# Will this change to a Trainium2 kernel pass its check?

The kernel runs 3 model parts in a row (electra, cnx2, lstm) on the 8 cores of one Trainium2 chip. It is written with Tile and Bass and kept as a source tree under src/, which a build step joins into one file. The check builds it, runs it in the instruction-level simulator with the race detector on, and compares the outputs with a reference. The source before the change passes.

## The change

~~~diff
--- a/src/cnx2/conv.py
+++ b/src/cnx2/conv.py
@@ -34,9 +34,9 @@
     norms.stats(k, rows, OWN, EPS, st, mv)
     norms.apply_halves(k, [n[:, :HALF], n[:, HALF:]], rows, OWN, mv)
     norms.turned(k, (2, 3), n, 4, OWN, COLS[b].cols(k, "g"), COLS[b].cols(k, "b"), hT)
-def run(k, b, port):
+def run(k, b):
     banks = conv(k, b)
     spin(k, 4, 8)
     norm(k, b, banks)
-    port.gather(k.sb(f"c{b}_hT")[:], "R p t c -> S p R t c")
+    k.x.gather(f"hTa{b}", k.sb(f"c{b}_hT")[:], "R p t c -> S p R t c")
 
--- a/src/cnx2/down.py
+++ b/src/cnx2/down.py
@@ -4,7 +4,7 @@
 from src.cnx2.config import CT, FM, HALO, OWN, T
 from src.cnx2.plan import COLS
 LEAD = 3
-def run(k, b, port, loads):
+def run(k, b, loads):
     ys, z = k.sb(f"c{b}_ys"), k.sb(f"c{b}_z")
     loads(k.stream.gate(behind=z[:, 0, :1]))
     banks = [k.ps(t, [P, T], F32, "down") for t in range(CT)]
@@ -21,7 +21,7 @@
             halos(k, s, ys)
         s.finished("pe", z, k.sb(f"c{b}_wdown"), k.sb(f"c{b}_sums"), k.sb("ones_f"))
         s.finished("dve", *banks, total, ys, k.sb(f"c{b}_plain"), k.sb(f"c{b}_grn"), k.sb(f"c{b}_li"), COLS[b].tile(k))
-    port.scatter(ys[:].rearrange("p s t c -> p s (t c)"), "R p S c -> S p R c")
+    k.x.scatter(f"yr{b}", ys[:].rearrange("p s t c -> p s (t c)"), "R p S c -> S p R c")
 def mean(k, b, s, total):
     nc, g, li, sums = k.nc, k.sb(f"c{b}_grn"), k.sb(f"c{b}_li"), k.sb(f"c{b}_sums")
     small, v = g[:, 3, :], nc.vector
--- a/src/cnx2/plan.py
+++ b/src/cnx2/plan.py
@@ -20,7 +20,7 @@
         Span(c + "res", (P, CT, cols), F32, "e_out" if b == 0 else "c0_sum", c + "sum"),
         Span(c + "n", (OWN, D), BF16, c + "conv", c + "conv"),
         Span(c + "hT", (P, CT, OWN), BF16, c + "conv", c + "up"),
-        Span(c + "hTa", (P, CORES, CT, OWN), BF16, "e_ffn" if b == 0 else "c0_down", c + "up"),
+        Span(c + "hTa", (P, CORES, CT, OWN), BF16, "begin", c + "up"),
         Span(c + "hid", (P, FM, T), BF16, c + "up", c + "down"),
         Span(c + "sq", (P, T), BF16, c + "up", c + "up"),
         Span(c + "z", (P, FM, T), BF16, c + "up", c + "down"),
@@ -28,9 +28,9 @@
         Span(c + "li", (P, CT), F32, c + "down", c + "down"),
         Span(c + "grn", (P, 4, FM), F32, c + "up", c + "down"),
         Span(c + "sum1", (1, 1), F32, c + "up", c + "down"),
-        Span(c + "sums", (1, CORES, 1), F32, c + "conv", c + "down"),
+        Span(c + "sums", (1, CORES, 1), F32, "begin", c + "down"),
         Span(c + "ys", (P, CORES, CT, cols), BF16, c + "conv", c + "sum"),
-        Span(c + "yr", (P, CORES, CT * cols), BF16, c + "conv", c + "sum"),
+        Span(c + "yr", (P, CORES, CT * cols), BF16, "begin", c + "sum"),
         Span(c + "st", (OWN, 2, 6), F32, c + "conv", c + "conv"),
         Span(c + "mv", (OWN, 4), F32, c + "conv", c + "conv"),
         *COLS[b].spans,
--- a/src/cnx2/up.py
+++ b/src/cnx2/up.py
@@ -3,8 +3,8 @@
 from src.common.types import ACT, ALU, CORES, F32, P
 from src.cnx2.config import CT, EPS, FF, FM, T
 from src.cnx2.plan import COLS
-def run(k, b, port, loads):
-    nc, h, hid = k.nc, k.sb(f"c{b}_hTa"), k.sb(f"c{b}_hid")
+def run(k, b, loads):
+    h, hid = k.sb(f"c{b}_hTa"), k.sb(f"c{b}_hid")
     loads(k.stream.gate(behind=h[:, 0, 0, :1]))
     wide = [k.ps(3 + m, [P, T], F32, "up") for m in range(FM)]
     plain = [k.ps((0, 1, 2, 7)[t], [P, T], F32, "plain") for t in range(4)]
@@ -22,7 +22,7 @@
         s.finished("dve", hid, k.sb(f"c{b}_z"), k.sb(f"c{b}_sq"), k.sb(f"c{b}_grn"))
         s.finished("pool", k.sb("half"))
         s.finished("one", total, k.sb(f"c{b}_sum1"))
-    port.gather(k.sb(f"c{b}_sum1")[:], "R o c -> S o R c")
+    k.x.gather(f"sums{b}", k.sb(f"c{b}_sum1")[:], "R o c -> S o R c")
 def widen(k, b, s, m, ps):
     nc, w, h, hid, g, sq = k.nc, *(k.sb(f"c{b}_{x}") for x in ("wup", "hTa", "hid", "grn", "sq"))
     last = group(k, ps[:, :], [(w[:, t, m * P : (m + 1) * P], h[:, :, t, :]) for t in range(CT)])
--- a/src/common/exchange.py
+++ b/src/common/exchange.py
@@ -3,44 +3,38 @@
 from concourse.replica_groups import get_cc_xor_peer_info
 from src.common.types import CORES, GROUP
 ARMS = 256
-class Port:
-    def __init__(self, c, dst):
-        self.c, self.dst = c, dst
-    def gather(self, src, pattern, **sizes):
-        self._send(src, repeat=pattern, sizes=sizes or None)
-    def scatter(self, src, pattern, **sizes):
-        self._send(src, rearrange=pattern, sizes=sizes or None)
-    def _send(self, src, **word):
-        inc = self.c.remote_dma_broadcast_einops(self.dst, src, remote_sem=self.c.sems[0], **word)
-        self.c.wait_inc(self.c.sems[0], inc, acquire=[self.dst])
-class Exchange:
-    def __init__(self, k):
-        self.k = k
-    @contextmanager
-    def open(self, dst, stream=None):
-        with self.k.tc.collective(replica_groups=GROUP, shared_outs=[dst], sems=1, stream=stream) as c:
-            yield Port(c, dst)
-    @contextmanager
-    def open_rank0(self, slots, stream="out", behind=None):
-        wholes, tc = [whole for whole, _ in slots], self.k.tc
+class Entry:
+    def __init__(self, k, c, buffers):
+        self.k, self.c = k, c
+        self.at = {name: (dst, sem) for (name, dst), sem in zip(buffers.items(), c.sems)}
+    def gather(self, name, src, pattern, **sizes):
+        self._send(name, src, repeat=pattern, sizes=sizes or None)
+    def scatter(self, name, src, pattern, **sizes):
+        self._send(name, src, rearrange=pattern, sizes=sizes or None)
+    def _send(self, name, src, **word):
+        dst, sem = self.at[name]
+        inc = self.c.remote_dma_broadcast_einops(dst, src, remote_sem=sem, **word)
+        self.c.wait_inc(sem, inc, acquire=[dst])
+    def to_rank0(self, name, slot, src, behind=None):
+        (dst, sem), pool = self.at[name], self.k.nc.gpsimd
         if behind is not None:
-            self.k.nc.gpsimd.tensor_copy(self.k.sb("scrap")[:1, :1], behind)
-        with tc.collective(replica_groups=GROUP, shared_outs=wholes, sems=1, stream=stream) as c:
-            def send(sources):
-                for arm in tc.SwitchCoreId([mybir.EngineType.Pool], n=ARMS):
-                    rank = arm.logical % CORES
-                    if rank:
-                        to = peer(arm, rank)
-                        for (_, slot), src in zip(slots, sources):
-                            c.remote_dma(
-                                slot(rank), src, remote_sem=c.sems[0],
-                                pid=to.peer_pid, routing_id=to.peer_routing_id, dma_engine_mask=to.peer_dma_mask,
-                            )
-                    else:
-                        c.wait_entry_barrier(synchronizes=wholes)
-                        queues = sum(peer(arm, r, sender=r).peer_dma_mask.bit_count() for r in range(1, CORES))
-                        c.wait_inc(c.sems[0], queues * len(slots), acquire=wholes)
-            yield send
+            pool.tensor_copy(self.k.sb("scrap")[:1, :1], behind)
+        for arm in self.k.tc.SwitchCoreId([mybir.EngineType.Pool], n=ARMS):
+            rank = arm.logical % CORES
+            if rank:
+                to = peer(arm, rank)
+                self.c.remote_dma(
+                    slot(rank), src, remote_sem=sem,
+                    pid=to.peer_pid, routing_id=to.peer_routing_id, dma_engine_mask=to.peer_dma_mask,
+                )
+            else:
+                queues = sum(peer(arm, r, sender=r).peer_dma_mask.bit_count() for r in range(1, CORES))
+                self.c.wait_inc(sem, queues, acquire=[dst])
 def peer(arm, xor, sender=0):
     return get_cc_xor_peer_info(arm.logical ^ sender, xor, node_id_4=arm.node_id_4)
+@contextmanager
+def entry(k, buffers):
+    with k.tc.collective(replica_groups=GROUP, shared_outs=list(buffers.values()), sems=len(buffers)) as c:
+        k.x = Entry(k, c, buffers)
+        yield
 
--- a/src/common/kernel.py
+++ b/src/common/kernel.py
@@ -1,12 +1,11 @@
 from src.common.arena import Arena
-from src.common.exchange import Exchange
 from src.common.stream import Stream
 class Kernel:
     def __init__(self, tc, ins, outs, stack, spans):
         self.tc, self.nc, self.ins, self.outs = tc, tc.nc, ins, outs
         self.arena = Arena(tc, stack, spans)
         self.stream = Stream(self)
-        self.exchange = Exchange(self)
+        self.x = None
         self._pid, self.flags = None, {}
     @property
     def pid(self):
--- a/src/electra/output.py
+++ b/src/electra/output.py
@@ -11,8 +11,7 @@
     clear_slots(k, k.sb("e_y")[:, 1:, :])
 def send(k, behind):
     y, n = k.sb("e_y"), HEAD + HALO + OWN
-    with k.exchange.open_rank0([(y[:n], lambda r: y[:n, r, :])], behind=behind) as send:
-        send([y[:n, 0, :]])
+    k.x.to_rank0("y0", lambda r: y[:n, r, :], y[:n, 0, :], behind)
 def store(k):
     y, n, out = k.sb("e_y"), HEAD + HALO + OWN, k.outs[0]
     k.nc.sync.dma_start(out=out[:FIRST, :].rearrange("(r p) n -> p r n", p=HEAD), in_=y[:HEAD])
--- a/src/electra/plan.py
+++ b/src/electra/plan.py
@@ -19,7 +19,7 @@
     Span("e_soft", (P, NT, 4), F32, "e_attn", "e_attn"),
     Span("e_oT", (E, T + HALO), BF16, "begin", "e_attn"),
     Span("e_mix", (E, CORES, NR), BF16, "e_attn", "e_proj"),
-    Span("e_mixT", (P, KT, NR), BF16, "e_attn", "e_proj"),
+    Span("e_mixT", (P, KT, NR), BF16, "begin", "e_proj"),
     Span("e_res", (NR, D), BF16, "begin", "e_proj"),
     Span("e_wo", (P, KT, D), BF16, "begin", "e_proj"),
     Span("e_orow", (1, 2 * D), BF16, "begin", "e_ffn"),
--- a/src/electra/proj.py
+++ b/src/electra/proj.py
@@ -32,5 +32,5 @@
 def project(k, sums):
     for c in range(KT):
         sums.add(k.sb("e_mixT")[:, c, :], k.sb("e_wo")[:, c, :], stop=c == KT - 1)
-    norm_transposed(k, sums, "g_a", "b_a", k.sb("e_x1T"), (2, 3, 4), (8, 4))
+    norm_transposed(k, sums, "g_a", "b_a", k.sb("e_x1T"), (2, 3, 4), (8, 2))
 
--- a/src/lstm/mlp.py
+++ b/src/lstm/mlp.py
@@ -1,7 +1,7 @@
 from src.common.matmul import copy, group
 from src.common.types import ACT, F32, P
 from src.lstm.config import FM, H, HT, Q, ROWS
-from src.lstm.plan import COLS, of, stream
+from src.lstm.plan import COLS, of
 def up(k, c, tiles=range(FM)):
     n, hid = of(k, c, "nTa"), of(k, c, "hid")
     for m in tiles:
@@ -15,11 +15,6 @@
         ps = k.ps((7, 4, 5)[n], [P, 512], F32, "mdown")
         group(k, ps[:], [(hid[:, m, :], k.sb(f"l_wmdown{m}")[:, cols]) for m in range(FM)])
         copy(k, ys[:, cols], ps[:], act=n % 2)
-def scatter(k, c, port):
-    port.scatter(of(k, c, "ys")[:], "R (S q) n -> S (R q) n", q=Q)
-def down(k, c, port):
-    partial(k, c)
-    scatter(k, c, port)
-def open_down(k, c):
-    return k.exchange.open(of(k, c, "yr")[:], stream=stream(c))
+def scatter(k, c):
+    k.x.scatter(f"yr{c}", of(k, c, "ys")[:], "R (S q) n -> S (R q) n", q=Q)
 
--- a/src/lstm/norm.py
+++ b/src/lstm/norm.py
@@ -1,18 +1,14 @@
 from src.common import norms
 from src.common.types import BF16
 from src.lstm.config import EPS, HS, HT, Q, ZP
-from src.lstm.plan import COLS, of, stream
+from src.lstm.plan import COLS, of
 def normalize(k, c):
     zr, n, mv = of(k, c, "zr"), of(k, c, "n"), of(k, c, "mv")
     norms.finish(k, zr[:, :, ZP:], Q, EPS, mv)
     norms.apply(k, n[:].rearrange("p (r n) -> p r n", n=HS), zr[:, :, :ZP].bitcast(BF16), Q, mv)
 def turned(k, c):
     norms.turned(k, (5, 6), of(k, c, "n"), HT - 2, Q, COLS.cols(k, "g_m"), COLS.cols(k, "b_m"), of(k, c, "nT"))
-def gather(k, c, port):
-    port.gather(of(k, c, "nT")[:], "R p t c -> S p R t c")
-def turn(k, c, port):
+def turn(k, c):
     turned(k, c)
-    gather(k, c, port)
-def open_turn(k, c):
-    return k.exchange.open(of(k, c, "nTa")[:], stream=stream(c))
+    k.x.gather(f"nTa{c}", of(k, c, "nT")[:], "R p t c -> S p R t c")
 
--- a/src/lstm/output.py
+++ b/src/lstm/output.py
@@ -23,9 +23,11 @@
     close_rows(k, c, open_rows(k, c))
 def clear(k):
     clear_slots(k, k.sb("l_y")[:])
-def open_send(k, parts, stream, behind=None):
-    y = k.sb("l_y")[:, parts.start : parts.stop, :]
-    return k.exchange.open_rank0([(y, lambda r: y[r * Q : (r + 1) * Q])], stream, behind), y[:Q]
+def memory(k, parts):
+    return k.sb("l_y")[:, parts.start : parts.stop, :]
+def send(k, name, parts, behind=None):
+    y = memory(k, parts)
+    k.x.to_rank0(name, lambda r: y[r * Q : (r + 1) * Q], y[:Q], behind)
 def store(k, c):
     k.nc.sync.dma_start(out=k.outs[2][c * ROWS : (c + 1) * ROWS, :], in_=k.sb("l_y")[:, c, :])
 
--- a/src/lstm/plan.py
+++ b/src/lstm/plan.py
@@ -11,17 +11,15 @@
     l = f"l{c}_"
     return [
         Span(l + "z", (ROWS, ZW), F32, "l_recur", "l_out"),
-        Span(l + "zr", (Q, CORES, ZW), F32, "l_recur", "l_out"),
+        Span(l + "zr", (Q, CORES, ZW), F32, "l_begin", "l_out"),
         Span(l + "mv", (Q, 4), F32, "l_recur", "l_out"),
         Span(l + "n", (Q, H), BF16, "l_recur", "l_out"),
         Span(l + "nT", (P, HT, Q), BF16, "l_recur", "l_out"),
-        Span(l + "nTa", (P, CORES, HT, Q), BF16, "l_recur", "l_out"),
+        Span(l + "nTa", (P, CORES, HT, Q), BF16, "l_begin", "l_out"),
         Span(l + "hid", (P, FM, ROWS), BF16, "l_recur", "l_out"),
         Span(l + "ys", (ROWS, H), BF16, "l_recur", "l_out"),
-        Span(l + "yr", (ROWS, H), BF16, "l_recur", "l_out"),
+        Span(l + "yr", (ROWS, H), BF16, "l_begin", "l_out"),
     ]
-def stream(c):
-    return f"rows{c % SETS}"
 def of(k, c, name):
     return k.sb(f"l{c % SETS}_{name}")
 SPANS = [
@@ -37,9 +35,9 @@
     Span("l_iota", (P, CT, HS), F32, "c0_up", "c1_up"),
     Span("l_sel", (P, CT, HS), BF16, "c1_up", "l_out"),
     Span("l_c", (P, CU), F32, "l_begin", "l_recur"),
-    Span("l_xg", (P, CORES, CT, POS), BF16, "c1_down", "l_recur"),
+    Span("l_xg", (P, CORES, CT, POS), BF16, "begin", "l_recur"),
     Span("l_xT", (P, CT, T), BF16, "l_begin", "l_out"),
-    Span("l_h", (P, STEPS + 1, KR, B), BF16, "c1_sum", "l_out"),
+    Span("l_h", (P, STEPS + 1, KR, B), BF16, "l_begin", "l_out"),
     *[Span(f"l_s{i}", (P, GATES, CU), F32, "l_begin", "l_recur") for i in range(2)],
     *[Span(f"l_t{i}", (P, 3, CU), F32, "l_begin", "l_recur") for i in range(2)],
     *[Span(f"l_hb{i}", (P, CU), BF16, "l_begin", "l_recur") for i in range(2)],
@@ -53,6 +51,10 @@
     *COLS.spans,
     *[s for c in range(SETS) for s in part_spans(c)],
 ]
+def buffers(k):
+    slots = {f"h{s}": k.sb("l_h")[:, s + 1].rearrange("p (a j) b -> p a (j b)", j=CH) for s in range(STEPS)}
+    parts = {f"{name}{c}": of(k, c, name)[:] for c in range(PARTS) for name in ("zr", "nTa", "yr")}
+    return slots | parts
 def specs(all8):
     return {
         "lstm_w_o": (None, all8),
--- a/src/lstm/proj.py
+++ b/src/lstm/proj.py
@@ -1,6 +1,6 @@
 from src.common.types import BF16, F32, P
 from src.lstm.config import B, CT, HS, KR, PART, Q, ZP
-from src.lstm.plan import of, stream
+from src.lstm.plan import of
 class Sums:
     def __init__(self, k, c):
         self.k, self.c = k, c
@@ -22,8 +22,7 @@
     z = of(k, c, "z")
     k.nc.vector.bn_stats(z[:, ZP:], ps[:])
     k.nc.scalar.copy(z[:, :ZP].bitcast(BF16), ps[:])
-    with k.exchange.open(of(k, c, "zr")[:], stream=stream(c)) as port:
-        port.scatter(z[:], "R (S q) n -> S q R n", q=Q)
+    k.x.scatter(f"zr{c}", z[:], "R (S q) n -> S q R n", q=Q)
 def open_part(k, c):
     sums = Sums(k, c)
     sums.inputs()
--- a/src/lstm/recur.py
+++ b/src/lstm/recur.py
@@ -1,6 +1,6 @@
 from src.common.warm import spin
 from src.lstm.cell import update
-from src.lstm.config import B, CH, CU, STEPS
+from src.lstm.config import B, CU, STEPS
 from src.lstm.gates import Gates
 REST = 4
 AHEAD = 6
@@ -10,21 +10,19 @@
     gates.state(stop=False)
     return gates
 def run(k, now, arrived, between):
-    h, x = k.sb("l_h"), k.sb("l_xT")
+    x = k.sb("l_xT")
     for step in range(STEPS):
-        slot = h[:, step + 1].rearrange("p (a j) b -> p a (j b)", j=CH)
-        with k.exchange.open(slot, stream="state") as port:
-            now.state() if step else now.inputs(stop=True)
-            arrived(step)
-            then = None
-            if step + 1 < STEPS:
-                rows = slice((step + 1) * B, (step + 2) * B)
-                then = Gates(k, step + 1, lambda t, rows=rows: x[:, t, rows])
-            hs = update(k, step, now.ps, lambda: then and then.inputs(AHEAD))
-            port.gather(hs[:], "R (p a) c -> S (R p) a c", a=CU // 16)
-            if then:
-                then.inputs()
-            now = then
+        now.state() if step else now.inputs(stop=True)
+        arrived(step)
+        then = None
+        if step + 1 < STEPS:
+            rows = slice((step + 1) * B, (step + 2) * B)
+            then = Gates(k, step + 1, lambda t, rows=rows: x[:, t, rows])
+        hs = update(k, step, now.ps, lambda: then and then.inputs(AHEAD))
+        k.x.gather(f"h{step}", hs[:], "R (p a) c -> S (R p) a c", a=CU // 16)
+        if then:
+            then.inputs()
+        now = then
         between(step)
         spin(k, 7, REST)
 
--- a/src/lstm/tail.py
+++ b/src/lstm/tail.py
@@ -8,9 +8,6 @@
         self.sums[c] = proj.open_part(self.k, c)
     def close_proj(self, c):
         proj.close_part(self.k, c, self.sums.pop(c))
-    def turn(self, c):
-        with norm.open_turn(self.k, c) as port:
-            norm.turn(self.k, c, port)
     def arrived(self, step):
         if 0 < step <= c_output.TILES:
             c_output.store(self.k, step - 1, self.k.stream.gate())
@@ -26,7 +23,7 @@
             norm.normalize(k, 0)
             self.open_proj(1)
         elif step == 6:
-            self.turn(0)
+            norm.turn(k, 0)
         elif step == 7:
             mlp.up(k, 0, (0, 1))
         elif step == 8:
@@ -36,9 +33,8 @@
             norm.normalize(k, 1)
             mlp.partial(k, 0)
         elif step == 10:
-            with mlp.open_down(k, 0) as port:
-                mlp.scatter(k, 0, port)
-            self.turn(1)
+            mlp.scatter(k, 0)
+            norm.turn(k, 1)
             self.open_proj(2)
         elif step == 11:
             mlp.up(k, 1)
@@ -46,27 +42,20 @@
         k = self.k
         self.close_proj(2)
         mlp.partial(k, 1)
-        with mlp.open_down(k, 1) as port:
-            mlp.scatter(k, 1, port)
+        mlp.scatter(k, 1)
         output.rows(k, 0)
-        with norm.open_turn(k, 2) as port:
-            norm.normalize(k, 2)
-            norm.turn(k, 2, port)
+        norm.normalize(k, 2)
+        norm.turn(k, 2)
         output.rows(k, 1)
-        opened, src = output.open_send(k, range(2), "out0", behind=plan.of(k, 2, "nTa")[:1, 0, 0, :1])
-        with opened as send:
-            send([src])
-        with mlp.open_down(k, 2) as port:
-            mlp.up(k, 2)
-            mlp.partial(k, 2)
-            mlp.scatter(k, 2, port)
+        output.send(k, "y01", range(2), behind=plan.of(k, 2, "nTa")[:1, 0, 0, :1])
+        mlp.up(k, 2)
+        mlp.partial(k, 2)
+        mlp.scatter(k, 2)
         output.store(k, 0)
         output.store(k, 1)
         banks = output.open_rows(k, 2)
-        opened, src = output.open_send(k, range(2, 3), "out1")
-        with opened as send:
-            spin(k, 2, 8)
-            output.close_rows(k, 2, banks)
-            send([src])
+        spin(k, 2, 8)
+        output.close_rows(k, 2, banks)
+        output.send(k, "y2", range(2, 3))
         output.store(k, 2)
 
--- a/src/schedule.py
+++ b/src/schedule.py
@@ -1,6 +1,7 @@
 from concourse import mybir
 from src.cnx2 import conv, down, plan as c_plan, taps, total, up
 from src.common import consts
+from src.common.exchange import entry
 from src.common.types import ACT, ALL
 from src.common.warm import idle, spin
 from src.electra import attention, ffn, output as e_output, plan as e_plan, proj, qkv
@@ -10,32 +11,35 @@
     return {**e_plan.specs(ALL), **c_plan.specs(ALL), **l_plan.specs(ALL)}
 def spans():
     return [*consts.SPANS, *e_plan.SPANS, *c_plan.SPANS, *l_plan.SPANS]
-def electra(k):
+def buffers(k):
+    blocks = {f"{name}{b}": k.sb(f"c{b}_{name}")[:] for b in range(2) for name in ("hTa", "sums", "yr")}
+    return {"mixT": k.sb("e_mixT")[:], **blocks, "y0": k.sb("e_y")[:], "xg": k.sb("l_xg")[:]}
+def start(k):
     e_plan.load_first(k)
     consts.build(k)
     begin.pick(k)
+    e_output.clear(k)
+def electra(k):
     e_plan.load_rest(k)
     for b in range(2):
         c_plan.load_params(k, b)
     c_plan.load_mask(k)
     attention.prepare(k)
     e_plan.load_residual(k)
-    e_output.clear(k)
     spin(k, 7, 7)
     k.stage("e_qkv")
     qkv.transpose_x(k)
     spin(k, 7, 3)
     qkv.project(k)
     k.stage("e_attn")
-    with k.exchange.open(k.sb("e_mixT")[:]) as port:
-        attention.attend(k)
-        port.scatter(k.sb("e_mix")[:], "R (p a) S c -> S (R p) a c", a=4)
+    attention.attend(k)
+    k.x.scatter("mixT", k.sb("e_mix")[:], "R (p a) S c -> S (R p) a c", a=4)
     k.nc.scalar.preload_act_table(ACT.Gelu_apprx_tanh)
     k.stage("e_proj")
     e_plan.COLS.build(k, 6)
     ps = proj.open_sums(k)
     c_plan.COLS[0].build(k, 7)
-    spin(k, 5, 12)
+    spin(k, 5, 9)
     proj.project(k, ps)
     k.stage("e_ffn")
     gate = k.stream.gate()
@@ -63,37 +67,35 @@
     ),
 }
 def block(k, b):
-    ex, loads = k.exchange.open, {name: lambda g, f=f: f[b](k, g) for name, f in LOADS.items()}
-    with ex(k.sb(f"c{b}_hTa")[:]) as port:
-        k.stage(f"c{b}_conv")
-        loads["begin"](k.stream.gate())
-        if b == 0:
-            down.prepare(k)
-        conv.run(k, b, port)
+    loads, name = {n: lambda g, f=f: f[b](k, g) for n, f in LOADS.items()}, "l_wback" if b else "l_win"
+    k.stage(f"c{b}_conv")
+    loads["begin"](k.stream.gate())
+    if b == 0:
+        down.prepare(k)
+    conv.run(k, b)
     if b == 0:
         c_plan.COLS[1].build(k, 6)
         e_output.rows(k)
         conv.residual(k)
         taps.bias(k, 1)
         taps.build(k, 1, range(4))
-    name = "l_wback" if b else "l_win"
     place.place_six(k, name, 0, 3 if b else 4)
-    idle(k, 7, 4)
-    with ex(k.sb(f"c{b}_sums")[:]) as port:
-        k.stage(f"c{b}_up")
-        up.run(k, b, port, loads["up"])
+    idle(k, 7, 5)
+    k.stage(f"c{b}_up")
+    up.run(k, b, loads["up"])
     if b:
         begin.select(k)
         e_output.store(k)
     else:
         begin.count(k)
-    with ex(k.sb(f"c{b}_yr")[:]) as port:
-        k.stage(f"c{b}_down")
-        down.run(k, b, port, loads["down"])
+    k.stage(f"c{b}_down")
+    down.run(k, b, loads["down"])
     if b == 0:
         taps.build(k, 1, range(4, 6))
     place.place_six(k, name, 6, 3 if b else 4)
     place.double(k, [f"{name}{t}" for t in range(12)])
+    if b:
+        l_output.clear(k)
     idle(k, 7, 5)
 def cnx2(k):
     block(k, 0)
@@ -101,15 +103,12 @@
     e_output.send(k, k.sb("c0_yr")[:1, 0, :1])
     total.first(k)
     block(k, 1)
-    with k.exchange.open(k.sb("l_xg")[:]) as port:
-        k.stage("c1_sum")
-        total.last(k)
-        port.gather(k.sb("c_yT")[:], "R p t c -> S p R t c")
+    k.stage("c1_sum")
+    total.last(k)
+    k.x.gather("xg", k.sb("c_yT")[:], "R p t c -> S p R t c")
 def lstm(k):
-    k.stage("l_begin")
     place.place(k, "l_bin", act=False)
     place.double(k, ["l_bin"])
-    l_output.clear(k)
     begin.first_state(k)
     l_plan.COLS.build(k, 7)
     k.stage("l_recur")
@@ -123,7 +122,11 @@
 def run(k):
     e = mybir.EngineType
     with k.tc.manual_schedule(engines={e.PE, e.Activation, e.DVE, e.Pool, e.SP}):
-        electra(k)
-        cnx2(k)
-        lstm(k)
+        start(k)
+        with entry(k, buffers(k)):
+            electra(k)
+            cnx2(k)
+        k.stage("l_begin")
+        with entry(k, l_plan.buffers(k) | {"y01": l_output.memory(k, range(2)), "y2": l_output.memory(k, range(2, 3))}):
+            lstm(k)
 
~~~

## Review

The diff replaces one collective per exchange with two long ones whose entries follow start(k) and k.stage("l_begin") in src/schedule.py. The hunks of that file come first. Which writes come ahead of the first entry, what order do stages and clears have in the unchanged source, and which functions hold the shared buffers?

~~~text
$ cat -n src/schedule.py | sed -n '1,80p'
1	from concourse import mybir
2	from src.cnx2 import conv, down, plan as c_plan, taps, total, up
3	from src.common import consts
4	from src.common.types import ACT, ALL
5	from src.common.warm import idle, spin
6	from src.electra import attention, ffn, output as e_output, plan as e_plan, proj, qkv
7	from src.lstm import begin, output as l_output, place, plan as l_plan, recur
8	from src.lstm.tail import Tail
9	def specs():
10	    return {**e_plan.specs(ALL), **c_plan.specs(ALL), **l_plan.specs(ALL)}
11	def spans():
12	    return [*consts.SPANS, *e_plan.SPANS, *c_plan.SPANS, *l_plan.SPANS]
13	def electra(k):
14	    e_plan.load_first(k)
15	    consts.build(k)
16	    begin.pick(k)
17	    e_plan.load_rest(k)
18	    for b in range(2):
19	        c_plan.load_params(k, b)
20	    c_plan.load_mask(k)
21	    attention.prepare(k)
22	    e_plan.load_residual(k)
23	    e_output.clear(k)
24	    spin(k, 7, 7)
25	    k.stage("e_qkv")
26	    qkv.transpose_x(k)
27	    spin(k, 7, 3)
28	    qkv.project(k)
29	    k.stage("e_attn")
30	    with k.exchange.open(k.sb("e_mixT")[:]) as port:
31	        attention.attend(k)
32	        port.scatter(k.sb("e_mix")[:], "R (p a) S c -> S (R p) a c", a=4)
33	    k.nc.scalar.preload_act_table(ACT.Gelu_apprx_tanh)
34	    k.stage("e_proj")
35	    e_plan.COLS.build(k, 6)
36	    ps = proj.open_sums(k)
37	    c_plan.COLS[0].build(k, 7)
38	    spin(k, 5, 12)
39	    proj.project(k, ps)
40	    k.stage("e_ffn")
41	    gate = k.stream.gate()
42	    for b in range(2):
43	        c_plan.load_weights(k, b, gate)
44	    l_plan.load_input(k, gate, range(4))
45	    y = ffn.ffn(k)
46	    taps.build(k, 0)
47	    taps.bias(k, 0)
48	    k.stage("e_out")
49	    ffn.finish(k, y)
50	    conv.take(k)
51	LOADS = {
52	    "begin": (
53	        lambda k, g: l_plan.load_input(k, g, range(4, 10)),
54	        lambda k, g: [l_plan.load_state(k, g, range(10, 12)), *(l_plan.load_up(k, g, i) for i in range(4))],
55	    ),
56	    "up": (
57	        lambda k, g: [l_plan.load_offset(k, g), l_plan.load_input(k, g, range(10, 12)), l_plan.load_state(k, g, range(6))],
58	        lambda k, g: [l_plan.load_small(k, g), l_plan.load_proj(k, g), l_plan.load_down(k, g, 0)],
59	    ),
60	    "down": (
61	        lambda k, g: l_plan.load_state(k, g, range(6, 10)),
62	        lambda k, g: [l_plan.load_down(k, g, m) for m in (1, 2)],
63	    ),
64	}
65	def block(k, b):
66	    ex, loads = k.exchange.open, {name: lambda g, f=f: f[b](k, g) for name, f in LOADS.items()}
67	    with ex(k.sb(f"c{b}_hTa")[:]) as port:
68	        k.stage(f"c{b}_conv")
69	        loads["begin"](k.stream.gate())
70	        if b == 0:
71	            down.prepare(k)
72	        conv.run(k, b, port)
73	    if b == 0:
74	        c_plan.COLS[1].build(k, 6)
75	        e_output.rows(k)
76	        conv.residual(k)
77	        taps.bias(k, 1)
78	        taps.build(k, 1, range(4))
79	    name = "l_wback" if b else "l_win"
80	    place.place_six(k, name, 0, 3 if b else 4)
~~~

src/schedule.py lines 13 to 23 show the loads, consts.build, begin.pick and e_output.clear, and lines 66 to 72 show stages opened inside a collective; the remote writers need the memory from the entry on. The next point follows from the Span hunks: in what order do the stages stand in src/common?

~~~text
$ grep -rnE '.*' src/common
src/common/params.py:1:from src.common.arena import Span
src/common/params.py:2:from src.common.types import BF16, F32, P
src/common/params.py:3:class Columns:
src/common/params.py:4:    def __init__(self, name, sizes, born, built, dies):
src/common/params.py:5:        self.name, self.sizes, self.first, n = name, sizes, {}, 0
src/common/params.py:6:        for key, rows in sizes.items():
src/common/params.py:7:            self.first[key] = n
src/common/params.py:8:            n += rows
src/common/params.py:9:        assert n <= P, (name, n)
src/common/params.py:10:        self.rows = n
src/common/params.py:11:        self.spans = [
src/common/params.py:12:            Span(f"{name}_raw", (n, P), BF16, born, built),
src/common/params.py:13:            Span(f"{name}_cols", (P, n), F32, born, dies),
src/common/params.py:14:        ]
src/common/params.py:15:    def load(self, k, sources, gate=None):
src/common/params.py:16:        raw = k.sb(f"{self.name}_raw")
src/common/params.py:17:        at = lambda key: raw[self.first[key] : self.first[key] + self.sizes[key], :]
src/common/params.py:18:        k.stream.load(raw, [(at(key), sources[key]) for key in self.sizes], gate=gate)
src/common/params.py:19:    def build(self, k, bank):
src/common/params.py:20:        ps = k.ps(bank, [P, self.rows], BF16, f"{self.name}_t")
src/common/params.py:21:        raw, cols = k.sb(f"{self.name}_raw"), k.sb(f"{self.name}_cols")
src/common/params.py:22:        k.nc.tensor.transpose(ps[:, :], raw[:, :], k.sb("ident")[: self.rows, : self.rows])
src/common/params.py:23:        k.nc.vector.tensor_copy(cols[:, :], ps[:, :])
src/common/params.py:24:    def tile(self, k):
src/common/params.py:25:        return k.sb(f"{self.name}_cols")
src/common/params.py:26:    def col(self, k, key, i=0):
src/common/params.py:27:        c = self.first[key] + i
src/common/params.py:28:        return k.sb(f"{self.name}_cols")[:, c : c + 1]
src/common/params.py:29:    def cols(self, k, key):
src/common/params.py:30:        c = self.first[key]
src/common/params.py:31:        return k.sb(f"{self.name}_cols")[:, c : c + self.sizes[key]]
src/common/stages.py:1:STAGES = (
src/common/stages.py:2:    "begin",
src/common/stages.py:3:    "e_qkv", "e_attn", "e_proj", "e_ffn", "e_out",
src/common/stages.py:4:    "c0_conv", "c0_up", "c0_down", "c0_sum",
src/common/stages.py:5:    "c1_conv", "c1_up", "c1_down", "c1_sum",
src/common/stages.py:6:    "l_begin", "l_recur", "l_proj", "l_norm", "l_mlp", "l_out",
src/common/stages.py:7:)
src/common/stages.py:8:ORDER = {name: i for i, name in enumerate(STAGES)}
src/common/stages.py:9:LAST = STAGES[-1]
(336 lines in all)
~~~

The stage lines of src/schedule.py leave open how long each span lives. Which Span lines stand in src/, with their first and last stages?

~~~text
$ grep -rnE 'Span\(' src
src/electra/plan.py:9:    *[Span(f"e_x{t}", (P, D), BF16, "begin", "e_qkv") for t in range(NT)],
src/electra/plan.py:10:    Span("e_xT", (P, KT, T), BF16, "e_qkv", "e_attn"),
src/electra/plan.py:11:    Span("e_wqk", (P, KT, 2 * E), BF16, "begin", "e_qkv"),
src/electra/plan.py:12:    Span("e_wv", (P, KT, E), BF16, "begin", "e_attn"),
src/electra/plan.py:13:    Span("e_brow", (1, 3 * E), BF16, "begin", "e_attn"),
src/electra/plan.py:14:    Span("e_qT", (E, T), BF16, "e_qkv", "e_attn"),
src/electra/plan.py:15:    Span("e_kT", (E, T), BF16, "e_qkv", "e_attn"),
src/electra/plan.py:16:    Span("e_v", (P, NT, E), BF16, "e_qkv", "e_attn"),
src/electra/plan.py:17:    *[Span(f"e_p{i}", (P, T), BF16, "e_attn", "e_attn") for i in range(NT)],
src/electra/plan.py:18:    *[Span(f"e_pT{i}", (P, NT, P), BF16, "e_attn", "e_attn") for i in range(2)],
src/electra/plan.py:19:    Span("e_soft", (P, NT, 4), F32, "e_attn", "e_attn"),
src/electra/plan.py:20:    Span("e_oT", (E, T + HALO), BF16, "begin", "e_attn"),
src/electra/plan.py:21:    Span("e_mix", (E, CORES, NR), BF16, "e_attn", "e_proj"),
src/electra/plan.py:22:    Span("e_mixT", (P, KT, NR), BF16, "e_attn", "e_proj"),
src/electra/plan.py:23:    Span("e_res", (NR, D), BF16, "begin", "e_proj"),
src/electra/plan.py:24:    Span("e_wo", (P, KT, D), BF16, "begin", "e_proj"),
src/electra/plan.py:25:    Span("e_orow", (1, 2 * D), BF16, "begin", "e_ffn"),
src/electra/plan.py:26:    Span("e_n", (NR, D), BF16, "e_proj", "e_out"),
src/electra/plan.py:27:    Span("e_x1T", (P, KT, NR), BF16, "e_proj", "e_ffn"),
src/electra/plan.py:28:    *[Span(f"e_wup{q}", (P, KT, FF // PIECES), BF16, "begin", "e_ffn") for q in range(PIECES)],
src/electra/plan.py:29:    *[Span(f"e_wdown{q}", (P, FT // PIECES, D), BF16, "begin", "e_ffn") for q in range(PIECES)],
src/electra/plan.py:30:    Span("e_hid", (P, FT, NR), BF16, "e_ffn", "e_ffn"),
src/electra/plan.py:31:    Span("e_st", (P, 2, 6), F32, "e_proj", "e_out"),
src/electra/plan.py:32:    Span("e_mv", (P, 4), F32, "e_proj", "e_out"),
src/electra/plan.py:33:    Span("e_yT", (P, KT, NR), BF16, "e_out", "c0_conv"),
src/electra/plan.py:34:    Span("e_y", (NR, CORES, D), BF16, "begin", "l_recur"),
src/cnx2/plan.py:15:        Span(c + "wup", (P, CT, FS), BF16, "begin", c + "up"),
src/cnx2/plan.py:16:        Span(c + "wdown", (P, FM, D), BF16, "begin", c + "down"),
src/cnx2/plan.py:17:        Span(c + "diag", (P, CT, TAPS, P), BF16, "begin", c + "conv"),
src/cnx2/plan.py:18:        Span(c + "bl", (P, CT), F32, "begin", c + "sum"),
src/cnx2/plan.py:19:        *([Span(c + "x", (P, CT, WIDE), BF16, "c0_sum", c + "conv")] if b else []),
src/cnx2/plan.py:20:        Span(c + "res", (P, CT, cols), F32, "e_out" if b == 0 else "c0_sum", c + "sum"),
src/cnx2/plan.py:21:        Span(c + "n", (OWN, D), BF16, c + "conv", c + "conv"),
src/cnx2/plan.py:22:        Span(c + "hT", (P, CT, OWN), BF16, c + "conv", c + "up"),
src/cnx2/plan.py:23:        Span(c + "hTa", (P, CORES, CT, OWN), BF16, "e_ffn" if b == 0 else "c0_down", c + "up"),
src/cnx2/plan.py:24:        Span(c + "hid", (P, FM, T), BF16, c + "up", c + "down"),
src/cnx2/plan.py:25:        Span(c + "sq", (P, T), BF16, c + "up", c + "up"),
src/cnx2/plan.py:26:        Span(c + "z", (P, FM, T), BF16, c + "up", c + "down"),
src/cnx2/plan.py:27:        Span(c + "plain", (P, CT, T), F32, c + "up", c + "down"),
src/cnx2/plan.py:28:        Span(c + "li", (P, CT), F32, c + "down", c + "down"),
(93 lines in all)
~~~

src/common/stages.py lines 1 to 7 give the stage order, and src/electra/plan.py line 34 keeps e_y from begin to l_recur. The printed lines did not show placement or release, and they did not reach the LSTM spans. The hazards are memory, early arrival in a buffer whose bytes are still in use, and clears after entry. How does src/common/arena.py, from which src/common/params.py line 1 imports Span, place and free tiles?

~~~text
$ cat -n src/common/arena.py | sed -n '1,80p'
1	from dataclasses import dataclass
2	import concourse.bass as bass
3	from src.common.stages import ORDER, STAGES
4	from src.common.types import BANK, size_of
5	ALIGN = 64
6	LIMIT = 207 * 1024
7	@dataclass(frozen=True)
8	class Span:
9	    name: str
10	    shape: tuple
11	    dtype: object
12	    born: str
13	    dies: str
14	    @property
15	    def bytes(self):
16	        n = size_of(self.dtype)
17	        for d in self.shape[1:]:
18	            n *= d
19	        return -(-n // ALIGN) * ALIGN
20	    def meets(self, other):
21	        return ORDER[self.born] <= ORDER[other.dies] and ORDER[other.born] <= ORDER[self.dies]
22	def place(spans):
23	    placed, at = [], {}
24	    for s in sorted(spans, key=lambda s: (-s.bytes, ORDER[s.born], s.name)):
25	        assert s.name not in at, s.name
26	        taken = sorted((at[t.name], at[t.name] + t.bytes) for t in placed if s.meets(t))
27	        off = 0
28	        for lo, hi in taken:
29	            if off + s.bytes <= lo:
30	                break
31	            off = max(off, hi)
32	        at[s.name] = off
33	        placed.append(s)
34	    return at
35	class Arena:
36	    def __init__(self, tc, stack, spans):
37	        self.spans = {s.name: s for s in spans}
38	        self.at = place(spans)
39	        self.top = max(self.at[s.name] + s.bytes for s in spans)
40	        assert self.top <= LIMIT, f"the plan needs {self.top} bytes of {LIMIT}"
41	        self.sbuf = stack.enter_context(tc.tile_pool(name="arena", bufs=1))
42	        self.psum = stack.enter_context(tc.tile_pool(name="banks", bufs=1, space=bass.MemoryType.PSUM))
43	        self.tiles, self.count, self.now = {}, 0, 0
44	    def stage(self, name):
45	        assert ORDER[name] >= self.now, name
46	        self.now = ORDER[name]
47	    def __call__(self, name):
48	        s = self.spans[name]
49	        assert ORDER[s.born] <= self.now <= ORDER[s.dies], f"{name} is not in use in stage {STAGES[self.now]}"
50	        if name not in self.tiles:
51	            self.tiles[name] = self.sbuf.tile(list(s.shape), s.dtype, name=name, offset=self.at[name])
52	        return self.tiles[name]
53	    def bank(self, first, shape, dtype, name):
54	        self.count += 1
55	        return self.psum.tile(list(shape), dtype, name=f"{name}_{self.count}", offset=first * BANK)
~~~

The earlier grep ended before the LSTM spans. The diff moves l_output.clear into block 1 and opens l_y, l_h and the per-part buffers at the second entry. What first and last stages and how many sets do those spans have in src/lstm/plan.py?

~~~text
$ cat -n src/lstm/plan.py | sed -n '1,60p'
1	import concourse.bass as bass
2	import numpy as np
3	from src.common.arena import Span
4	from src.common.params import Columns
5	from src.common.types import BF16, CORES, F32, P
6	from src.lstm.config import B, CH, CT, CU, FM, FS, GATES, H, HS, HT, IN, KR, KT, PARTS, POS, Q, ROWS, STEPS, T, ZW
7	COLS = Columns("l", dict(b_mup=FM, g_m=HT, b_m=HT), "c1_up", "l_begin", "l_out")
8	RAW = (("e_ffn", "c0_conv"), ("c0_conv", "c0_down"), ("c0_up", "c1_conv"), ("c0_down", "c1_down"))
9	SETS = 3
10	def part_spans(c):
11	    l = f"l{c}_"
12	    return [
13	        Span(l + "z", (ROWS, ZW), F32, "l_recur", "l_out"),
14	        Span(l + "zr", (Q, CORES, ZW), F32, "l_recur", "l_out"),
15	        Span(l + "mv", (Q, 4), F32, "l_recur", "l_out"),
16	        Span(l + "n", (Q, H), BF16, "l_recur", "l_out"),
17	        Span(l + "nT", (P, HT, Q), BF16, "l_recur", "l_out"),
18	        Span(l + "nTa", (P, CORES, HT, Q), BF16, "l_recur", "l_out"),
19	        Span(l + "hid", (P, FM, ROWS), BF16, "l_recur", "l_out"),
20	        Span(l + "ys", (ROWS, H), BF16, "l_recur", "l_out"),
21	        Span(l + "yr", (ROWS, H), BF16, "l_recur", "l_out"),
22	    ]
23	def stream(c):
24	    return f"rows{c % SETS}"
25	def of(k, c, name):
26	    return k.sb(f"l{c % SETS}_{name}")
27	SPANS = [
28	    *[Span(f"l_win{t}_raw", (P, GATES, HS), BF16, *RAW[t // 6]) for t in range(KT)],
29	    *[Span(f"l_wback{r}_raw", (P, GATES, HS), BF16, *RAW[2 + r // 6]) for r in range(KR)],
30	    *[Span(f"l_win{t}", (P, CH, GATES, CU), BF16, RAW[t // 6][1], "l_recur") for t in range(KT)],
31	    *[Span(f"l_wback{r}", (P, CH, GATES, CU), BF16, RAW[2 + r // 6][1], "l_recur") for r in range(KR)],
32	    Span("l_bin_raw", (1, GATES, HS), BF16, "c1_up", "l_begin"),
33	    Span("l_bin", (1, CH, GATES, CU), BF16, "l_begin", "l_recur"),
34	    Span("l_h0", (B, H), BF16, "c1_up", "l_begin"),
35	    Span("l_c0", (P, HS), BF16, "c1_up", "l_begin"),
36	    Span("l_off", (P, 1), F32, "c0_conv", "c1_up"),
37	    Span("l_iota", (P, CT, HS), F32, "c0_up", "c1_up"),
38	    Span("l_sel", (P, CT, HS), BF16, "c1_up", "l_out"),
39	    Span("l_c", (P, CU), F32, "l_begin", "l_recur"),
40	    Span("l_xg", (P, CORES, CT, POS), BF16, "c1_down", "l_recur"),
41	    Span("l_xT", (P, CT, T), BF16, "l_begin", "l_out"),
42	    Span("l_h", (P, STEPS + 1, KR, B), BF16, "c1_sum", "l_out"),
43	    *[Span(f"l_s{i}", (P, GATES, CU), F32, "l_begin", "l_recur") for i in range(2)],
44	    *[Span(f"l_t{i}", (P, 3, CU), F32, "l_begin", "l_recur") for i in range(2)],
45	    *[Span(f"l_hb{i}", (P, CU), BF16, "l_begin", "l_recur") for i in range(2)],
46	    *[Span(f"l_hs{i}", (CU, P), BF16, "l_begin", "l_recur") for i in range(2)],
47	    Span("l_wo", (P, KR, HS), BF16, "c1_up", "l_out"),
48	    Span("l_brow", (1, HS + H), BF16, "c1_up", "l_out"),
49	    *[Span(f"l_wmup{t}", (P, 3, FS), BF16, "c1_conv", "l_out") for t in range(HT // 3)],
50	    *[Span(f"l_wmdown{m}", (P, H), BF16, "c1_up", "l_out") for m in range(FM)],
51	    Span("l_pick", (ROWS, Q), BF16, "begin", "l_out"),
52	    Span("l_y", (ROWS, PARTS, H), BF16, "begin", "l_out"),
53	    *COLS.spans,
54	    *[s for c in range(SETS) for s in part_spans(c)],
55	]
56	def specs(all8):
57	    return {
58	        "lstm_w_o": (None, all8),
59	        "lstm_b_o": (all8,),
60	        "lstm_w_mup": (None, all8),
~~~

src/common/arena.py lines 22 to 33 place a span at the lowest gap among spans it meets by stage, so early birth keeps buffers apart; src/lstm/plan.py line 52 keeps l_y from begin to l_out. The clears moved in the diff remain open. Which engine and which constants do clear and clear_slots use, and which lines write e_y or l_y?

~~~text
$ grep -rnE 'def clear|clear_slots|memset|memzero|scrap|def pick|l_pick|zeros|"[el]_y"|half|exchange\.|affine_select|iota\(' src
src/electra/output.py:1:from src.common.clear import clear as clear_slots
src/electra/output.py:9:    copy(k, k.sb("e_y")[:NR, 0, :], ps[:NR, :], act=True)
src/electra/output.py:10:def clear(k):
src/electra/output.py:11:    clear_slots(k, k.sb("e_y")[:, 1:, :])
src/electra/output.py:13:    y, n = k.sb("e_y"), HEAD + HALO + OWN
src/electra/output.py:14:    with k.exchange.open_rank0([(y[:n], lambda r: y[:n, r, :])], behind=behind) as send:
src/electra/output.py:17:    y, n, out = k.sb("e_y"), HEAD + HALO + OWN, k.outs[0]
src/electra/plan.py:34:    Span("e_y", (NR, CORES, D), BF16, "begin", "l_recur"),
src/electra/attention.py:37:    k.nc.gpsimd.memset(k.sb("e_oT")[:, T:], 0.0)
src/cnx2/down.py:46:    k.nc.gpsimd.memset(ys[:, 0, :, :HALO], 0.0)
src/cnx2/down.py:47:    k.nc.gpsimd.memset(ys[:, CORES - 1, :, HALO + OWN :], 0.0)
src/cnx2/up.py:23:        s.finished("pool", k.sb("half"))
src/cnx2/up.py:36:    s.done(nc.gpsimd.tensor_tensor(g[:, 1, m : m + 1], total, k.sb("half")[:], ALU.pow), "pool")
src/schedule.py:30:    with k.exchange.open(k.sb("e_mixT")[:]) as port:
src/schedule.py:66:    ex, loads = k.exchange.open, {name: lambda g, f=f: f[b](k, g) for name, f in LOADS.items()}
src/schedule.py:104:    with k.exchange.open(k.sb("l_xg")[:]) as port:
src/common/clear.py:1:def clear(k, slots):
src/common/clear.py:2:    zeros = k.sb("zeros")[: slots.shape[0], :256]
src/common/clear.py:3:    flat = slots.rearrange("p r n -> p (r n)").rearrange("p (r n) -> p r n", n=zeros.shape[-1])
src/common/clear.py:4:    k.nc.scalar.copy(flat, zeros.unsqueeze(1).to_broadcast(list(flat.shape)))
src/common/warm.py:4:    z = k.sb("zeros")
src/common/consts.py:6:    Span("zeros", (P, 512), BF16, "begin", LAST),
src/common/consts.py:10:    Span("minus_half", (P, 1), F32, "begin", LAST),
src/common/consts.py:11:    Span("half", (P, 1), F32, "begin", LAST),
src/common/consts.py:12:    Span("scrap", (1, 1), BF16, "begin", LAST),
src/common/consts.py:16:    v.memset(k.sb("zeros")[:], 0.0)
src/common/consts.py:18:    v.memset(k.sb("ones")[:], 1.0)
src/common/consts.py:19:    v.memset(k.sb("ones_f")[:], 1.0)
src/common/consts.py:20:    v.memset(k.sb("minus_half")[:], -0.5)
src/common/consts.py:21:    v.memset(k.sb("half")[:], 0.5)
src/common/exchange.py:27:            self.k.nc.gpsimd.tensor_copy(self.k.sb("scrap")[:1, :1], behind)
src/common/norms.py:12:    k.nc.gpsimd.tensor_tensor(mv[:, 1:2], mv[:, 1:2], k.sb("minus_half")[:rows, :], ALU.pow)
src/lstm/recur.py:16:        with k.exchange.open(slot, stream="state") as port:
src/lstm/proj.py:25:    with k.exchange.open(of(k, c, "zr")[:], stream=stream(c)) as port:
src/lstm/norm.py:17:    return k.exchange.open(of(k, c, "nTa")[:], stream=stream(c))
src/lstm/output.py:1:from src.common.clear import clear as clear_slots
src/lstm/output.py:17:    y, out = of(k, c, "yr"), k.sb("l_y")
src/lstm/output.py:20:        group(k, ps[:Q, :], [(k.sb("l_pick")[:], y[:, cols])], start=False)
src/lstm/output.py:24:def clear(k):
src/lstm/output.py:25:    clear_slots(k, k.sb("l_y")[:])
(50 lines in all)
~~~

The diff keeps collective, wait_inc and remote_dma, and drops wait_entry_barrier at rank 0 of the old open_rank0. Both entries now also take many semaphores at once. In which file of lib/concourse do collective, wait_entry_barrier, its synchronizes argument and the entry semaphores stand?

~~~text
$ grep -rnE 'wait_entry_barrier|def collective|entry_barrier|class .*Collective|shared_outs' lib/concourse
(library or docs, not printed)
~~~

The clears use a Scalar copy of zeros (src/common/clear.py line 4), and consts.py line 16 sets zeros on Vector earlier. The library grep pointed to lib/concourse/tile.py lines 603 to 994. What does the collective promise there about the barrier and the wait?

~~~text
$ cat -n lib/concourse/tile.py | sed -n '605,684p'
(library or docs, not printed)
~~~

The same grep in lib/concourse/tile.py named line 938 as a place that waits once for the entry barrier. How is that wait ordered, and on which engine does it run?

~~~text
$ cat -n lib/concourse/tile.py | sed -n '708,787p'
(library or docs, not printed)
~~~

The documentation in lib/concourse/tile.py shows that signal and waits share the Pool order, that a wait needs acquire for data, and that a ready signal waits, on the slots it takes, for the arrivals announced so far, except those settled. It did not show how many slots a collective may take, nor what the exit does to outputs that died. Which assertion or limit governs sems, and does leaving the context touch shared_outs?

~~~text
$ grep -rnE 'sems: int|sems (<|>|<=|>=) |MAX_|NUM_.*(SLOT|SEM)|ring_slots|in self\.shared_outs|in shared_outs|shared_outs=|at most .*(sems|slots)|def collective|def wait_entry_barrier|slots? (are|is) free|collective_sem' lib/concourse/tile.py
(library or docs, not printed)
~~~

The memory hazard stands beside the slot and exit questions. The placement at src/common/arena.py line 40 asserts 207 KiB, and born begin makes more spans meet. Which constants set the sizes in the plans of the three parts?

~~~text
$ grep -rnE '^[A-Z][A-Z0-9_, ]* = [^\[]*[0-9A-Z]' src
src/electra/proj.py:6:HALF = D // 2
src/electra/config.py:2:T = 640
src/electra/config.py:3:NT = T // P
src/electra/config.py:4:D = 512
src/electra/config.py:5:KT = D // P
src/electra/config.py:6:E = D // CORES
src/electra/config.py:7:FF = 2048
src/electra/config.py:8:FT = FF // P
src/electra/config.py:9:EPS = 1e-5
src/electra/config.py:10:SCALE = 0.125
src/electra/config.py:11:FIRST = 256
src/electra/config.py:12:HEAD = FIRST // CORES
src/electra/config.py:13:OWN = (T - FIRST) // CORES
src/electra/config.py:14:HALO = 3
src/electra/config.py:15:WIDE = OWN + 2 * HALO
src/electra/config.py:16:NR = HEAD + WIDE
src/electra/plan.py:6:COLS = Columns("e", dict(b_up=FT, g_a=KT, b_a=KT, g_m=KT, b_m=KT), "begin", "e_proj", "e_out")
src/electra/plan.py:7:PIECES = 4
src/electra/attention.py:8:HALF = T // 2
src/electra/ffn.py:7:LEAD = 3
src/electra/ffn.py:8:BANKS = 4
src/electra/ffn.py:9:PER = FT // PIECES
src/electra/qkv.py:5:HALF = T // 2
src/cnx2/down.py:6:LEAD = 3
src/cnx2/config.py:2:T = 384
src/cnx2/config.py:3:D = 768
src/cnx2/config.py:4:CT = D // P
src/cnx2/config.py:5:FF = 3072
src/cnx2/config.py:6:FS = FF // CORES
src/cnx2/config.py:7:FM = FS // P
src/cnx2/config.py:8:TAPS = 7
src/cnx2/config.py:9:OWN = T // CORES
src/cnx2/config.py:10:HALO = TAPS // 2
src/cnx2/config.py:11:WIDE = OWN + 2 * HALO
src/cnx2/config.py:12:EPS = 1e-6
src/cnx2/config.py:13:BLOCKS = 2
src/cnx2/output.py:4:TILES = T // P
src/cnx2/conv.py:8:HALF = D // 2
src/common/stages.py:8:ORDER = {name: i for i, name in enumerate(STAGES)}
src/common/stages.py:9:LAST = STAGES[-1]
(91 lines in all)
~~~

The last results named NUM_COLLECTIVE_SEM_LANES (lib/concourse/tile.py line 54), a default of 8 slots at line 1478 and a fitting rule at lines 2038 to 2042, and config constants in src; no exit access of shared_outs was shown. The second entry asks for one slot per step, nine part slots and two more. How large is the lane limit, and where is the ring raised on demand?

~~~text
$ grep -rnE 'NUM_COLLECTIVE_SEM_LANES|collective_sem_count (=|<|>)|ring = |sems <= |slots_in_use\(' lib/concourse
(library or docs, not printed)
~~~

The value of NUM_COLLECTIVE_SEM_LANES was not shown; lib/concourse/tile.py line 2112 shows that the ring takes the larger of its count and sems. The lane limit, total placed bytes and the exit code therefore remain open. The lines that were read close the reuse hazard.

## Verdict

1. The change replaces one collective per transfer with two long ones. Before, each transfer had its own ready signal; now one signal per entry admits every later write.
2. Early arrival in reused bytes: arena.py lines 20 to 33 keep spans apart if their stages meet. The diff gives e_mixT, hTa, sums, yr and l_xg birth at begin, and zr, nTa, yr and l_h at l_begin. e_y and l_y already live from begin (electra/plan.py line 34, lstm/plan.py line 52). This hazard is closed.
3. Clear after arrival: clear.py line 4 copies zeros, set at consts.py line 16. The e_y clear now precedes the first entry, after consts.build; the l_y clear in block 1 precedes the second. The signal likely waits for these writes, so a clear cannot erase a peer's rows.
4. Local writes during an entry: e_y slot 0 (electra/output.py line 9) is no remote slot, since only nonzero ranks send, each to its own slot.
5. Counts: within an entry each buffer has its own slot and one send set, and SETS is 3, so increments of that entry's other exchanges cannot meet a wait. Acquire names the buffer.
6. Rank 0 no longer waits for the barrier explicitly; it sends in both entries, and sends wait for it (tile.py line 994).
7. Open: the lane limit, the total bytes against 207 KiB, and whether exit touches dead outputs. The lane limit weighs most; tile.py line 2112 lets the ring grow, so it likely fits.

Forecast: passes.

## The check

~~~text
tile_stack_electra_cnx2_lstm.py: 45 modules, 1427 lines
Relative error of output 0 in the simulator: 4.383e-03
Relative error of output 1 in the simulator: 5.666e-03
Relative error of output 2 in the simulator: 6.750e-03
1 passed
~~~

## What the pass rests on

The check passed with outputs inside tolerance, which settles the open lane limit, placement and exit questions for this tree but not why it is safe. The own slot per buffer was named in step 5 of the Verdict. Which line of src/common/exchange.py assigns the slots, and which lines pass one to the sends and waits?

~~~text
$ cat -n src/common/exchange.py | sed -n '1,42p'
1	from contextlib import contextmanager
2	from concourse import mybir
3	from concourse.replica_groups import get_cc_xor_peer_info
4	from src.common.types import CORES, GROUP
5	ARMS = 256
6	class Entry:
7	    def __init__(self, k, c, buffers):
8	        self.k, self.c = k, c
9	        self.at = {name: (dst, sem) for (name, dst), sem in zip(buffers.items(), c.sems)}
10	    def gather(self, name, src, pattern, **sizes):
11	        self._send(name, src, repeat=pattern, sizes=sizes or None)
12	    def scatter(self, name, src, pattern, **sizes):
13	        self._send(name, src, rearrange=pattern, sizes=sizes or None)
14	    def _send(self, name, src, **word):
15	        dst, sem = self.at[name]
16	        inc = self.c.remote_dma_broadcast_einops(dst, src, remote_sem=sem, **word)
17	        self.c.wait_inc(sem, inc, acquire=[dst])
18	    def to_rank0(self, name, slot, src, behind=None):
19	        (dst, sem), pool = self.at[name], self.k.nc.gpsimd
20	        if behind is not None:
21	            pool.tensor_copy(self.k.sb("scrap")[:1, :1], behind)
22	        for arm in self.k.tc.SwitchCoreId([mybir.EngineType.Pool], n=ARMS):
23	            rank = arm.logical % CORES
24	            if rank:
25	                to = peer(arm, rank)
26	                self.c.remote_dma(
27	                    slot(rank), src, remote_sem=sem,
28	                    pid=to.peer_pid, routing_id=to.peer_routing_id, dma_engine_mask=to.peer_dma_mask,
29	                )
30	            else:
31	                queues = sum(peer(arm, r, sender=r).peer_dma_mask.bit_count() for r in range(1, CORES))
32	                self.c.wait_inc(sem, queues, acquire=[dst])
33	def peer(arm, xor, sender=0):
34	    return get_cc_xor_peer_info(arm.logical ^ sender, xor, node_id_4=arm.node_id_4)
35	@contextmanager
36	def entry(k, buffers):
37	    with k.tc.collective(replica_groups=GROUP, shared_outs=list(buffers.values()), sems=len(buffers)) as c:
38	        k.x = Entry(k, c, buffers)
39	        yield
~~~

The slot per buffer is the candidate for removal; whether the simulator reports a wait that other increments can meet is not yet shown. Which lines of lib/concourse/bass_interp.py or its stubs raise or describe SemaphoreRace?

~~~text
$ grep -rnE 'SemaphoreRace|class .*RaceCondition|semaphore race' lib/concourse
(library or docs, not printed)
~~~

Line 9 of src/common/exchange.py pairs each buffer with a slot, lines 15 to 17 use it for send and wait, and lib/concourse/race_detector.pyi line 42 has a SemaphoreRace class. If all buffers of an entry count on slot 0, does the detector report waits that increments of another exchange can meet?

Line 9 of src/common/exchange.py gives every buffer of an entry its own slot, so that a wait on one buffer counts the arrivals of that exchange. One entry signal now covers several exchanges. With slot 0 for all, a fast core can send hTa0 to a slow core that still lacks another core's mixT share, since no signal between them holds it back. Those increments can meet the mixT wait, and a read may come before the missing share. The detector should report the mixed count.

~~~diff
--- a/src/common/exchange.py
+++ b/src/common/exchange.py
@@ -6,7 +6,7 @@
 class Entry:
     def __init__(self, k, c, buffers):
         self.k, self.c = k, c
-        self.at = {name: (dst, sem) for (name, dst), sem in zip(buffers.items(), c.sems)}
+        self.at = {name: (dst, c.sems[0]) for name, dst in buffers.items()}
     def gather(self, name, src, pattern, **sizes):
         self._send(name, src, repeat=pattern, sizes=sizes or None)
     def scatter(self, name, src, pattern, **sizes):
~~~

The build should accept the patch, and the run should end in a semaphore race on a wait of the first entry: SemaphoreRace or a worker's race error that names slot 0's semaphore.

~~~text
tile_stack_electra_cnx2_lstm.py: 45 modules, 1427 lines
E   concourse.bass_interp.WorkerRaceCondition: Worker process crashed during simulation: 1 (exit code 1), 2 (exit code 1), 3 (exit code 1), 4 (exit code 1), 5 (exit code 1), 6 (exit code 1), 7 (exit code 1), 8 (exit code 1)
E   Worker 1 raised bass_rust.SemaphoreRace: core 3 (I-919) increments semaphore 117:collective_0_88 from 18 to 20 and is ordered neither after PE's earlier waits for it nor after every update those waits counted: on hardware it may be what one of them saw instead.
E   (The other workers' errors are in this exception's `raised`, and on stderr.)
1 failed
~~~

## Why

In src/common/exchange.py, line 9 gives each buffer of an entry its own slot, and _send (lines 14 to 17) uses that slot for the send and for the wait_inc that acquires the buffer. The changed kernel passed. With slot 0 for all buffers of an entry, the run ended in SemaphoreRace: core 3 increments semaphore 117 from 18 to 20, ordered neither after PE's earlier waits for it nor after every update those waits counted. The message does not name the exchanges involved. The runs do not isolate the earlier births in the three plan.py files or the moved clears of e_y and l_y. In these runs, exchanges that shared one open collective held with a slot per buffer and failed with one slot for all of them.

Read before the verdict: src/schedule.py:1-80, src/common/arena.py:1-80, src/lstm/plan.py:1-60, lib/concourse/tile.py:605-684, lib/concourse/tile.py:708-787.
